# Will this change to a Trainium2 kernel pass its check?

The kernel runs 3 model parts in a row (switch, bloom560, glmedge) on the 8 cores of one Trainium2 chip. It is written with Tile and Bass and kept as a source tree under src/, which a build step joins into one file. The check builds it, runs it in the instruction-level simulator with the race detector on, and compares the outputs with a reference. The source before the change passes.

## The change

~~~diff
--- a/src/bloom560/sections.py
+++ b/src/bloom560/sections.py
@@ -32,11 +32,11 @@
         biases = prepare.biases(k)
         warm(k, 3, 9)
         after(k, k.nc.sync, "zall2_1")
-        load.load_up(k, (6,))
+        load.load_up(k, (3, 4, 5, 6))
         k.dve.wait(k.nc.sync, biases)
         load.load_up(k, (2, 7))
         load.load_row_biases(k)
-        load.load_down(k, range(4))
+        load.load_down(k, range(3))
         attention.attention(k, biases)
 def feed(k):
     nc = k.nc
@@ -52,7 +52,7 @@
         warm(k, 2, 7)
         arrived, *ticks = outproj.project(k)
         k.pe.wait(nc.sync, arrived)
-        late = load.load_down(k, range(4, 8))
+        late = load.load_down(k, range(3, 8))
         k.pe.wait(nc.sync, ticks[1])
         loaded = glm_load.load_gate_up(k) | {"g": gain}
         ready = outproj.norm(k, ticks)
--- a/src/switch/attention.py
+++ b/src/switch/attention.py
@@ -4,29 +4,28 @@
 class Attention(Units):
     units = [(0, i, 1024) for i in range(8)] + [(1, i, 1024) for i in range(4)]
     on_dve = (1, 3, 5, 7, 9)
-    def __init__(self, k, tokens, keys, queries, first_v, ones):
+    def __init__(self, k, tokens, keys, queries, ones):
         super().__init__(k)
         a = k.a
         self.key, self.v = a.k1, a.v1
         self.s, self.p, self.pt, self.nat, self.negm, self.rec, self.back = a.s1, a.p1, a.pt1, a.nat1, a.negm1, a.rec1, a.flip
         self.tokens, self.ones, self.ready = tokens, ones, {0: [*keys, queries]}
-        self.v0 = qkv.values(k, 0, first_v, ones)
-    def second_q(self):
-        self.q1 = qkv.project(self.k, qkv.Q, 1, self.tokens)
+    def first_v(self):
+        self.v0 = qkv.values(self.k, 0, qkv.project_v(self.k, 0, self.tokens, range(3, 4)), self.ones)
+    def second(self):
+        k = self.k
+        k.act.wait(k.nc.tensor, self.v0)
+        self.q1 = qkv.project(k, qkv.Q, 1, self.tokens)
+        self.ready[4] = [qkv.queries(k, 1, self.q1, on_act=True)]
     def second_v(self):
-        self.ready[4] = [qkv.queries(self.k, 1, self.q1, on_act=True)]
-        self.pv1 = qkv.project_v(self.k, 1, self.tokens, range(4))
-    def take_v(self):
         k = self.k
-        self.v1 = qkv.values(k, 1, self.pv1, self.ones)
+        self.v1 = qkv.values(k, 1, qkv.project_v(k, 1, self.tokens, range(4)), self.ones)
         k.act.wait(k.nc.vector, self.ready[4][0][1])
         self.qb = qkv.query_b(k, self.q1)
         self.ready[8] = [(k.dve, self.qb)]
     def score(self, u):
         for counter, tick in self.ready.get(u, ()):
             counter.wait(self.k.nc.tensor, tick)
-        if u == 0:
-            self.k.act.wait(self.k.nc.tensor, self.v0)
         super().score(u)
     def turn(self, u):
         if u == 1:
@@ -49,5 +48,5 @@
         out = mix[0:64, :, 64 * g : 64 * g + 64] if g < 2 else mix[64:128, :, bass.ds(self.k.half * 64, 64)]
         return out.rearrange("p s (b j) -> p b s j", b=2), turned.rearrange("p (b s j) -> p b s j", b=2, s=8)
     def run(self):
-        super().run({0: self.second_q, 1: self.second_v, 2: self.take_v})
+        super().run({0: self.first_v, 1: self.second, 2: self.second_v})
 
--- a/src/switch/outproj.py
+++ b/src/switch/outproj.py
@@ -13,8 +13,7 @@
     for lo, hi in WIDE:
         for r in range(8):
             last = nc.tensor.matmul(a.ps[:, lo:hi], a.got1[:, r, :], a.wo1[:, r, lo:hi], start=False, stop=r == 7)
-            if r == 7 or not ticks:
-                ticks.append(k.pe(last))
+        ticks.append(k.pe(last))
     return ticks
 def select(k, ticks):
     nc, a, pe, act, dve = k.nc, k.a, k.pe, k.act, k.dve
--- a/src/switch/qkv.py
+++ b/src/switch/qkv.py
@@ -32,19 +32,20 @@
     a, v = k.a, k.nc.vector
     k.pe.wait(v, projected)
     return k.dve(v.tensor_scalar_mul(tiles(a.qb1[:], back=True), natural(a.ps[:, bass.ds(k.half * 512 + 3072, 512)]), a.sides[:, 1:2]))
+VALUES = (7, 5)
 def project_v(k, n, tokens, parts):
     nc, a = k.nc, k.a
     for i in parts:
         at = 512 * n + 128 * i
         for t in range(KT):
             tokens.wait(nc.tensor, "out", n, t)
-            last = nc.tensor.matmul(a.bank(1 + 4 * n)[:, 128 * i : 128 * i + 128], a.h1t[:, t, at : at + 128], heads(k, V, t), start=t == 0, stop=t == KT - 1)
+            last = nc.tensor.matmul(a.bank(VALUES[n])[:, 128 * i : 128 * i + 128], a.h1t[:, t, at : at + 128], heads(k, V, t), start=t == 0, stop=t == KT - 1)
     return k.pe(last)
 def values(k, n, projected, ones):
     a, s = k.a, k.nc.scalar
     k.pe.wait(s, projected)
     k.pool.wait(s, ones)
-    v = a.bank(1 + 4 * n).rearrange("p (i c) -> p i c", i=4)
+    v = a.bank(VALUES[n]).rearrange("p (i c) -> p i c", i=4)
     for head, at in ((0, k.half_s * 64), (1, 64 - k.half_s * 64)):
         last = s.copy(a.v1[:, 4 * n : 4 * n + 4, head, 0:64], v[:, :, bass.ds(at, 64)])
     return k.act(last)
--- a/src/switch/sections.py
+++ b/src/switch/sections.py
@@ -22,9 +22,9 @@
         left_out = prepare.zero(k)
         got_x = front.load_x(k, 0)
         got_c = columns.direct(k, a.ga1, "switch_g_a", 6)
-        got_w = qkv.load_w(k, (qkv.K, qkv.Q))
+        got_w = qkv.load_w(k, (qkv.K,))
         got_x |= front.load_x(k, 1)
-        got_w |= qkv.load_w(k, (qkv.V,))
+        got_w |= qkv.load_w(k, (qkv.Q, qkv.V))
         k.find_index()
         got_b = load.load_bias(k)
         load.load_out_projection(k)
@@ -51,16 +51,20 @@
             x.scale(i)
             if i % 2:
                 x.turn(i // 2)
+        x.square(4)
         k.dve.wait(nc.vector, gain)
-        for b in range(3):
-            x.out(0, b)
-        landed(nc.tensor, *got_w.values())
+        x.out(0, 1)
+        x.square(5)
+        x.rstd(2)
+        x.out(0, 0)
+        x.out(0, 2)
+        landed(nc.tensor, got_w[qkv.K])
         first_k = qkv.project(k, qkv.K, 0, x)
+        landed(nc.tensor, got_w[qkv.Q])
         first_q = qkv.project(k, qkv.Q, 0, x)
-        for i in range(4, 8):
-            x.square(i)
-            if i % 2:
-                x.rstd(i // 2)
+        x.square(6)
+        x.square(7)
+        x.rstd(3)
         for i in range(4, 8):
             x.scale(i)
             if i % 2:
@@ -68,9 +72,10 @@
         keys = [qkv.keys(k, 0, first_k, on_act=True)]
         for b in range(3):
             x.out(1, b)
-        first_v = qkv.project_v(k, 0, x, range(1))
+        landed(nc.tensor, got_w[qkv.V])
+        qkv.project_v(k, 0, x, range(2))
         second_k = qkv.project(k, qkv.K, 1, x)
-        first_v = qkv.project_v(k, 0, x, range(1, 4))
+        qkv.project_v(k, 0, x, range(2, 3))
         k.dve.wait(nc.scalar, sides)
         queries = qkv.queries(k, 0, first_q, on_act=True)
         keys.append(qkv.keys(k, 1, second_k, on_act=False))
@@ -78,7 +83,7 @@
             nc.vector.wait_ge(*ticket)
         k.pool.wait(nc.vector, zeros)
         k.pool.wait(nc.tensor, late)
-        attention.Attention(k, x, keys, queries, first_v, ones).run()
+        attention.Attention(k, x, keys, queries, ones).run()
         warm(k, 0, 4)
 def dispatch(k):
     a = k.a
@@ -95,9 +100,7 @@
         k.dve(k.nc.vector.tensor_copy(a.gm1f[:], a.gm1[:]))
         outproj.begin(k)
         touch(k, pe="wo1", act="sent", dve="h1", bank=6)
-        arrived, *ticks = outproj.project(k)
-        k.pe.wait(k.nc.sync, arrived)
-        bloom_load.load_up(k, (0, 1))
+        ticks = outproj.project(k)
         outproj.select(k, ticks)
         finished(k, k.act, "sent")
         finished(k, k.dve, "sent")
@@ -120,7 +123,7 @@
         k.pe.wait(nc.sync, arrived)
         got_down = load.load_expert(k, "down")
         bloom_load.load_out_projection(k)
-        bloom_load.load_up(k, (3, 4, 5))
+        bloom_load.load_up(k, (0, 1))
         aside = prepare.alongside(k)
         hid = experts.gate_up(k, ready, aside)
         for _ in aside:
~~~

## Review

Nothing has been printed yet besides the change itself, which moves weight loads, PSUM banks and matmul order. Which files does the source tree hold, so that the placement of memory and the counters can be found?

~~~text
$ wc -l src/*
    1 src/NAME
   45 src/bloom560/attention.py
    4 src/bloom560/config.py
   24 src/bloom560/front.py
   36 src/bloom560/load.py
   35 src/bloom560/mlp.py
   52 src/bloom560/outproj.py
   23 src/bloom560/plan.py
   59 src/bloom560/prepare.py
   34 src/bloom560/qkv.py
   71 src/bloom560/sections.py
  206 src/build.py
   40 src/common/arena.py
   16 src/common/columns.py
   55 src/common/constants.py
   48 src/common/exchange.py
   26 src/common/kernel.py
   16 src/common/norm.py
   32 src/common/order.py
   92 src/common/softmax.py
   21 src/common/stream.py
   17 src/common/warm.py
    3 src/glmedge/config.py
   32 src/glmedge/front.py
   13 src/glmedge/load.py
   71 src/glmedge/mlp.py
   16 src/glmedge/plan.py
   23 src/glmedge/sections.py
   29 src/main.py
   32 src/schedule.py
   52 src/switch/attention.py
   12 src/switch/combine.py
    6 src/switch/config.py
   71 src/switch/experts.py
   48 src/switch/fallback.py
   54 src/switch/front.py
   22 src/switch/load.py
   53 src/switch/outproj.py
   43 src/switch/plan.py
   50 src/switch/qkv.py
   70 src/switch/route.py
  128 src/switch/sections.py
 1781 total
~~~

The tree holds 42 files, with src/switch/sections.py at 128 lines. Which order of loads, projections and waits does the unchanged src/switch/sections.py set, and which tiles does it name?

~~~text
$ cat -n src/switch/sections.py | sed -n '1,80p'
1	from src.bloom560 import load as bloom_load
2	from src.bloom560 import prepare
3	from src.common import columns, constants
4	from src.common.norm import LN_EXP
5	from src.common.order import finished, section
6	from src.common.stream import landed
7	from src.common.warm import touch, warm
8	from src.switch import attention, experts, front, load, outproj, qkv, route
9	def attend(k):
10	    nc, a = k.nc, k.a
11	    with section(
12	        k, "switch_attention",
13	        pe="ps ident zeros x1all h1t w_raw qa1 qb1 k1 p1 pt1 v1 nat1 flip",
14	        act="ps x1all junk_s r1 ga1f h1t qa1 k1 sides v1 s1 negm1 p1 pt1",
15	        dve="ps ga1 ga1f x1all junk_v r1 h1t side sides k1 qa1 qb1 bias_a bias_b s1 negm1 pt1 rec1 nat1 mix1",
16	        pool=constants.ALL + " gx2 bx2 wext2 v1 mix1",
17	    ):
18	        nc.scalar.preload_act_table_set(LN_EXP)
19	        ident, filled, late = constants.build(k)
20	        ones = k.pool(nc.gpsimd.memset(a.v1[:, :, :, 64:65], 1.0))
21	        zeros = k.pool(nc.gpsimd.memset(a.mix1[:], 0.0))
22	        left_out = prepare.zero(k)
23	        got_x = front.load_x(k, 0)
24	        got_c = columns.direct(k, a.ga1, "switch_g_a", 6)
25	        got_w = qkv.load_w(k, (qkv.K, qkv.Q))
26	        got_x |= front.load_x(k, 1)
27	        got_w |= qkv.load_w(k, (qkv.V,))
28	        k.find_index()
29	        got_b = load.load_bias(k)
30	        load.load_out_projection(k)
31	        load.load_own_tokens(k)
32	        route.load_gates(k)
33	        columns.direct(k, a.gm1, "switch_g_m", 6)
34	        load.load_expert(k, "gate")
35	        load.load_expert(k, "up")
36	        bloom_load.load_qkv(k, left_out)
37	        bloom_load.load_vectors(k)
38	        columns.load_turned(k)
39	        x = front.Tokens(k, got_x)
40	        sides = constants.sides(k, filled)
41	        k.pool.wait(nc.tensor, filled)
42	        warm(k, 3, 7)
43	        for i in range(4):
44	            x.square(i)
45	            if i % 2:
46	                x.rstd(i // 2)
47	        nc.vector.wait_ge(*got_c)
48	        gain = k.dve(nc.vector.tensor_copy(a.ga1f[:], a.ga1[:]))
49	        k.dve.wait(nc.scalar, gain)
50	        for i in range(4):
51	            x.scale(i)
52	            if i % 2:
53	                x.turn(i // 2)
54	        k.dve.wait(nc.vector, gain)
55	        for b in range(3):
56	            x.out(0, b)
57	        landed(nc.tensor, *got_w.values())
58	        first_k = qkv.project(k, qkv.K, 0, x)
59	        first_q = qkv.project(k, qkv.Q, 0, x)
60	        for i in range(4, 8):
61	            x.square(i)
62	            if i % 2:
63	                x.rstd(i // 2)
64	        for i in range(4, 8):
65	            x.scale(i)
66	            if i % 2:
67	                x.turn(i // 2)
68	        keys = [qkv.keys(k, 0, first_k, on_act=True)]
69	        for b in range(3):
70	            x.out(1, b)
71	        first_v = qkv.project_v(k, 0, x, range(1))
72	        second_k = qkv.project(k, qkv.K, 1, x)
73	        first_v = qkv.project_v(k, 0, x, range(1, 4))
74	        k.dve.wait(nc.scalar, sides)
75	        queries = qkv.queries(k, 0, first_q, on_act=True)
76	        keys.append(qkv.keys(k, 1, second_k, on_act=False))
77	        for ticket in got_b:
78	            nc.vector.wait_ge(*ticket)
79	        k.pool.wait(nc.vector, zeros)
80	        k.pool.wait(nc.tensor, late)
~~~

Where does the memory plan of the switch layer place the tiles that src/switch/sections.py names?

~~~text
$ cat -n src/switch/plan.py | sed -n '1,43p'
1	from src.common.arena import A0, BF, F32, I32, WD2, WU2, stack
2	from src.switch.config import SLOTS
3	E0 = WD2
4	N0 = WU2 + 37_376
5	PLAN = {
6	    **stack(E0, ("w_e_gate", [6, 1536], BF), ("w_e_up", [6, 1536], BF), ("w_e_down", [12, 768], BF), end=WU2),
7	    **stack(N0, ("w_raw", [3, 6, 192], BF)),
8	    **stack(N0 + 11_520, ("wo1", [8, 768], BF), end=WU2 + 65_536),
9	    **stack(WU2 + 28_672, ("xo", [768], BF)),
10	    **stack(WU2 + 30_720, ("bias_a", [1920], BF), ("bias_b", [1408], BF), end=N0),
11	    **stack(A0, ("x1all", [8, 768], BF), ("h1t", [6, 1024], BF)),
12	    **stack(A0, ("s1", [2, 1024], F32), ("p1", [2, 1024], BF), ("pt1", [2, 1024], BF), ("nat1", [4, 64], BF)),
13	    **stack(A0 + 24_576, ("qa1", [1024], BF), ("k1", [1024], BF), ("v1", [8, 2, 65], BF), ("qb1", [512], BF), ("mix1", [8, 128], BF), ("got1", [8, 128], BF)),
14	    **stack(
15	        A0 + 35_872,
16	        ("sel", [2, 128], BF), ("comb", [2, 128], BF), ("compact", [2, 256], BF), ("expand", [2, 2, 128], BF),
17	        ("sent_in", [2, 768], BF), ("back_in", [2, 768], BF),
18	    ),
19	    **stack(WU2 + 21_504, ("junk_v", [768], BF), ("junk_s", [768], BF)),
20	    **stack(
21	        A0,
22	        ("h1", [768], BF), ("sent", [2, 768], BF), ("hc", [6, SLOTS], BF), ("hid1", [12, 192], BF), ("eo", [2, 768], BF),
23	        ("back", [2, 768], BF), ("relu1", [2, SLOTS], F32), end=A0 + 22_016,
24	    ),
25	    **stack(
26	        A0 + 48_160,
27	        ("r1", [8], F32), ("negm1", [12], F32), ("rec1", [4], F32), ("rr", [8], F32), ("rhl", [2], BF), end=A0 + 48_640,
28	    ),
29	}
30	FALLBACK = stack(
31	    A0 + 18_912,
32	    ("fh", [768], BF), ("ft", [6, 128], BF), ("facc", [768], F32), ("fw", [2, 6, 128], BF), ("fd", [768], BF), ("frelu", [128], F32),
33	    ("fhid", [128], BF), ("fgate", [1], F32), ("fterm", [2, 768], BF), end=A0 + 35_872,
34	)
35	ROUTE = stack(
36	    WU2 + 61_184,
37	    ("count", [256], F32),
38	    ("pos16", [2, 16], F32),
39	    ("row16", [2], F32),
40	    ("counti", [256], I32),
41	    ("gown", [8], BF), ("gownf", [8], F32), ("gall", [8, 8], BF), ("mown", [8], BF), ("mall", [8, 8], BF), ("mine", [8], BF), ("mexp", [8, 16], BF),
42	    ("rank", [8], F32), ("val", [2, 2], F32), ("nrow", [2], F32), ("nrowb", [2], BF), ("cnt", [64], F32), ("selg", [2, 128], BF), ("ncmax", [12], F32), ("flag", [2], I32), end=WU2 + 65_536,
43	)
~~~

The change uses VALUES banks 7 and 5 in place of banks 1 and 5. Which banks do project, keys, queries and query_b in src/switch/qkv.py read and write?

~~~text
$ cat -n src/switch/qkv.py | sed -n '1,50p'
1	import concourse.bass as bass
2	from src.common.kernel import ACTF
3	from src.switch.config import KT
4	Q, K, V = range(3)
5	def natural(half):
6	    return half.rearrange("p (i t q) -> p t q i", i=4, q=32)
7	def tiles(half, back=False):
8	    x = half.rearrange("p (t u) -> p t u", t=4)
9	    return (x[:, :, ::-1] if back else x).rearrange("p t (q i) -> p t q i", i=4)
10	def load_w(k, names):
11	    a, ins = k.a, k.ins
12	    return {m: k.stream.load(a.w_raw, a.w_raw[:, m, :, :], ins[f"switch_w_{'qkv'[m]}"][:, :].rearrange("(p k) c -> p k c", p=128)) for m in names}
13	def heads(k, m, t):
14	    return k.a.w_raw[:, m, t, bass.ds(k.half_t * 64, 128)]
15	def project(k, m, n, tokens):
16	    nc, a = k.nc, k.a
17	    for t in range(KT):
18	        tokens.wait(nc.tensor, "out", n, t)
19	        last = nc.tensor.matmul(a.bank({Q: 6, K: 2}[m] + n), heads(k, m, t), a.h1t[:, t, 512 * n : 512 * n + 512], start=t == 0, stop=t == KT - 1)
20	    return k.pe(last)
21	def keys(k, n, projected, on_act):
22	    nc, out, in_ = k.nc, tiles(k.a.k1[:, 512 * n : 512 * n + 512]), natural(k.a.bank(2 + n))
23	    eng, c, copy = (nc.scalar, k.act, nc.scalar.copy) if on_act else (nc.vector, k.dve, nc.vector.tensor_copy)
24	    k.pe.wait(eng, projected)
25	    return c, c(copy(out, in_))
26	def queries(k, n, projected, on_act):
27	    nc, out, in_, own = k.nc, tiles(k.a.qa1[:, 512 * n : 512 * n + 512], back=True), natural(k.a.bank(6 + n)), k.a.sides[:, 0:1]
28	    eng, c = (nc.scalar, k.act) if on_act else (nc.vector, k.dve)
29	    k.pe.wait(eng, projected)
30	    return c, c(eng.activation(out, in_, ACTF.Copy, scale=own) if on_act else eng.tensor_scalar_mul(out, in_, own))
31	def query_b(k, projected):
32	    a, v = k.a, k.nc.vector
33	    k.pe.wait(v, projected)
34	    return k.dve(v.tensor_scalar_mul(tiles(a.qb1[:], back=True), natural(a.ps[:, bass.ds(k.half * 512 + 3072, 512)]), a.sides[:, 1:2]))
35	def project_v(k, n, tokens, parts):
36	    nc, a = k.nc, k.a
37	    for i in parts:
38	        at = 512 * n + 128 * i
39	        for t in range(KT):
40	            tokens.wait(nc.tensor, "out", n, t)
41	            last = nc.tensor.matmul(a.bank(1 + 4 * n)[:, 128 * i : 128 * i + 128], a.h1t[:, t, at : at + 128], heads(k, V, t), start=t == 0, stop=t == KT - 1)
42	    return k.pe(last)
43	def values(k, n, projected, ones):
44	    a, s = k.a, k.nc.scalar
45	    k.pe.wait(s, projected)
46	    k.pool.wait(s, ones)
47	    v = a.bank(1 + 4 * n).rearrange("p (i c) -> p i c", i=4)
48	    for head, at in ((0, k.half_s * 64), (1, 64 - k.half_s * 64)):
49	        last = s.copy(a.v1[:, 4 * n : 4 * n + 4, head, 0:64], v[:, :, bass.ds(at, 64)])
50	    return k.act(last)
~~~

The change alters the hook list of Attention.run and drops the wait on v0 in score. What does the unchanged src/switch/attention.py do in order?

~~~text
$ cat -n src/switch/attention.py | sed -n '1,52p'
1	import concourse.bass as bass
2	from src.common.softmax import Units
3	from src.switch import qkv
4	class Attention(Units):
5	    units = [(0, i, 1024) for i in range(8)] + [(1, i, 1024) for i in range(4)]
6	    on_dve = (1, 3, 5, 7, 9)
7	    def __init__(self, k, tokens, keys, queries, first_v, ones):
8	        super().__init__(k)
9	        a = k.a
10	        self.key, self.v = a.k1, a.v1
11	        self.s, self.p, self.pt, self.nat, self.negm, self.rec, self.back = a.s1, a.p1, a.pt1, a.nat1, a.negm1, a.rec1, a.flip
12	        self.tokens, self.ones, self.ready = tokens, ones, {0: [*keys, queries]}
13	        self.v0 = qkv.values(k, 0, first_v, ones)
14	    def second_q(self):
15	        self.q1 = qkv.project(self.k, qkv.Q, 1, self.tokens)
16	    def second_v(self):
17	        self.ready[4] = [qkv.queries(self.k, 1, self.q1, on_act=True)]
18	        self.pv1 = qkv.project_v(self.k, 1, self.tokens, range(4))
19	    def take_v(self):
20	        k = self.k
21	        self.v1 = qkv.values(k, 1, self.pv1, self.ones)
22	        k.act.wait(k.nc.vector, self.ready[4][0][1])
23	        self.qb = qkv.query_b(k, self.q1)
24	        self.ready[8] = [(k.dve, self.qb)]
25	    def score(self, u):
26	        for counter, tick in self.ready.get(u, ()):
27	            counter.wait(self.k.nc.tensor, tick)
28	        if u == 0:
29	            self.k.act.wait(self.k.nc.tensor, self.v0)
30	        super().score(u)
31	    def turn(self, u):
32	        if u == 1:
33	            self.k.act.wait(self.k.nc.tensor, self.v1)
34	        super().turn(u)
35	    def mix(self, u):
36	        if u == 0:
37	            self.k.act.wait(self.k.nc.tensor, self.v1)
38	            self.k.dve.wait(self.k.nc.tensor, self.qb)
39	        super().mix(u)
40	    def q(self, head, tile):
41	        return (self.k.a.qb1 if head else self.k.a.qa1)[:, 128 * tile : 128 * tile + 128]
42	    def bias(self, head, tile, n):
43	        table, at = (self.k.a.bias_b, 128 * (3 - tile)) if head else (self.k.a.bias_a, 128 * (7 - tile))
44	        return table[:, at : at + n]
45	    def weights(self, p, j):
46	        return p[:, 512 * (j // 4) + j % 4 : 512 * (j // 4) + 512 : 4]
47	    def sent(self, g, turned):
48	        mix = self.k.a.mix1
49	        out = mix[0:64, :, 64 * g : 64 * g + 64] if g < 2 else mix[64:128, :, bass.ds(self.k.half * 64, 64)]
50	        return out.rearrange("p s (b j) -> p b s j", b=2), turned.rearrange("p (b s j) -> p b s j", b=2, s=8)
51	    def run(self):
52	        super().run({0: self.second_q, 1: self.second_v, 2: self.take_v})
~~~

Attention extends Units, whose run takes a hook list. Which banks do score, softmax, turn and mix in src/common/softmax.py use?

~~~text
$ cat -n src/common/softmax.py | sed -n '1,80p'
1	from src.common.arena import BF
2	from src.common.kernel import ACTF, ALU, chain
3	NARROW = ((slice(0, 65), slice(0, 64), 64), (slice(65, 130), slice(0, 64), 64))
4	WIDE = ((slice(0, 128), slice(0, 64), 64), (slice(2, 130), slice(63, 127), 127))
5	class Units:
6	    key = v = s = p = pt = nat = negm = rec = back = None
7	    units = on_dve = ()
8	    columns = NARROW
9	    def __init__(self, k):
10	        self.k, self.t = k, {}
11	    def score(self, u):
12	        k, nc, (head, tile, n) = self.k, self.k.nc, self.units[u]
13	        if u >= 2:
14	            k.dve.wait(nc.tensor, self.t["max", u - 2])
15	        out = k.a.bank(2 * (u % 2), 2)
16	        for x in range(0, n, 512):
17	            last = nc.tensor.matmul(out[:, x : min(n, x + 512)], self.q(head, tile), self.key[:, x : min(n, x + 512)], start=True, stop=True)
18	        self.t["score", u] = k.pe(last)
19	    def maximum(self, u):
20	        k, v, (head, tile, n) = self.k, self.k.nc.vector, self.units[u]
21	        k.pe.wait(v, self.t["score", u])
22	        if u >= 2:
23	            k.act.wait(v, self.t["exp", u - 2])
24	        self.t["max", u] = k.dve(v.tensor_tensor_reduce(
25	            out=self.s[:, u % 2, 0:n], in0=k.a.bank(2 * (u % 2), 2)[:, 0:n], in1=self.bias(head, tile, n), scale=-1.0, scalar=3.0e38,
26	            op0=ALU.add, op1=ALU.min, accum_out=self.negm[:, u : u + 1],
27	        ))
28	    def exp(self, u):
29	        k, s, n = self.k, self.k.nc.scalar, self.units[u][2]
30	        k.dve.wait(s, self.t["max", u])
31	        if u >= 2:
32	            k.pe.wait(s, self.t["turn", u - 2])
33	        self.t["exp", u] = k.act(s.activation(self.p[:, u % 2, 0:n], self.s[:, u % 2, 0:n], ACTF.Exp, bias=self.negm[:, u : u + 1], scale=-1.0))
34	    def turn(self, u):
35	        k, nc, n = self.k, self.k.nc, self.units[u][2]
36	        k.act.wait(nc.tensor, self.t["exp", u])
37	        if u >= 2:
38	            counter, tick = self.t["copy", u - 2]
39	            counter.wait(nc.tensor, tick)
40	        for j in range(n // 128):
41	            last = nc.tensor.transpose(k.a.bank(4 + u % 2, dtype=BF)[:, 128 * j : 128 * j + 128], self.weights(self.p[:, u % 2, :], j), k.a.ident[:])
42	        self.t["turn", u] = k.pe(last)
43	    def copy(self, u):
44	        k, nc, n = self.k, self.k.nc, self.units[u][2]
45	        eng, c, copy = (nc.vector, k.dve, nc.vector.tensor_copy) if u in self.on_dve else (nc.scalar, k.act, nc.scalar.copy)
46	        k.pe.wait(eng, self.t["turn", u])
47	        if u >= 2:
48	            k.pe.wait(eng, self.t["mix", u - 2])
49	        self.t["copy", u] = c, c(copy(self.pt[:, u % 2, 0:n], k.a.bank(4 + u % 2, dtype=BF)[:, 0:n]))
50	    def mix(self, u):
51	        k, nc, (head, _, n) = self.k, self.k.nc, self.units[u]
52	        counter, tick = self.t["copy", u]
53	        counter.wait(nc.tensor, tick)
54	        if u % 4 == 0 and u >= 8:
55	            k.dve.wait(nc.tensor, self.t["sent", u // 4 - 2])
56	        taken = self.columns[head][0]
57	        out, v = k.a.bank(6 + u // 4 % 2)[:, 128 * (u % 4) :][:, 0 : taken.stop - taken.start], self.v[:].rearrange("p j h e -> p j (h e)")
58	        self.t["mix", u] = k.pe(chain(nc, out, ((self.pt[:, u % 2, 128 * j : 128 * j + 128], v[:, j, taken]) for j in range(n // 128))))
59	    def normalize(self, g):
60	        k, v, (_, own, total) = self.k, self.k.nc.vector, self.columns[self.units[4 * g][0]]
61	        out = k.a.bank(6 + g % 2).rearrange("p (u e) -> p u e", u=4)
62	        k.pe.wait(v, self.t["mix", 4 * g + 3])
63	        k.dve.wait(v, k.dve(v.reciprocal(self.rec[:, 0:4], out[:, :, total])))
64	        self.t["nat", g] = k.dve(v.tensor_tensor(self.nat[:], out[:, :, own], self.rec[:, 0:4].unsqueeze(2).broadcast_to([128, 4, 64]), op=ALU.mult))
65	    def send(self, g):
66	        k, nc = self.k, self.k.nc
67	        k.dve.wait(nc.tensor, self.t["nat", g])
68	        turned = k.a.bank(6 + g % 2, dtype=BF)[0:64, 0:512]
69	        for u in range(4):
70	            last = nc.tensor.transpose(turned[:, 128 * u : 128 * u + 128], self.nat[:, u, :], self.back[:])
71	        k.pe.wait(nc.vector, k.pe(last))
72	        out, in_ = self.sent(g, turned)
73	        self.t["sent", g] = k.dve(nc.vector.tensor_copy(out, in_))
74	    def run(self, beside=None):
75	        n = len(self.units)
76	        for step in range(n + 5):
77	            if step < n:
78	                self.score(step)
79	                self.maximum(step)
80	            if 1 <= step <= n:
~~~

The change reorders square, rstd and out calls on Tokens. What do these calls in src/switch/front.py write, on which engine, and which ticks do they need?

~~~text
$ cat -n src/switch/front.py | sed -n '1,54p'
1	from src.common.arena import BF
2	from src.common.kernel import ACTF
3	from src.common.norm import mean_square
4	from src.switch.config import D, EPS, KT
5	TURNED = (0, 4, 5)
6	def load_x(k, half):
7	    x, got = k.ins["switch_x"][512 * half : 512 * half + 512, :].rearrange("(p i) f -> p i f", i=4), {}
8	    for i in (0, 2):
9	        ticket = k.stream.load(k.a.x1all, k.a.x1all[:, 4 * half + i : 4 * half + i + 2, :], x[:, i : i + 2, :])
10	        got |= {4 * half + i: ticket, 4 * half + i + 1: ticket}
11	    return got
12	class Tokens:
13	    def __init__(self, k, got):
14	        self.k, self.got, self.ticks = k, got, {}
15	    def wait(self, engine, *key):
16	        counter, tick = self.ticks[key]
17	        counter.wait(engine, tick)
18	    def square(self, i):
19	        nc, a = self.k.nc, self.k.a
20	        eng, c, junk = (nc.scalar, self.k.act, a.junk_s) if i % 2 else (nc.vector, self.k.dve, a.junk_v)
21	        eng.wait_ge(*self.got[i])
22	        if i >= 2:
23	            self.wait(eng, "square", i - 2)
24	        self.ticks["square", i] = c, c(mean_square(nc, eng, junk[:], a.x1all[:, i, :], D, a.r1[:, i : i + 1]))
25	    def rstd(self, j):
26	        a, s, act = self.k.a, self.k.nc.scalar, self.k.act
27	        r = a.r1[:, 2 * j : 2 * j + 2]
28	        for i in (2 * j, 2 * j + 1):
29	            self.wait(s, "square", i)
30	        act.wait(s, act(s.activation(r, r, ACTF.Ln, bias=EPS)))
31	        self.ticks["rstd", j] = act, act(s.activation(r, r, ACTF.Exp, scale=-0.5))
32	    def scale(self, i):
33	        x, v = self.k.a.x1all[:, i, :], self.k.nc.vector
34	        self.wait(v, "rstd", i // 2)
35	        self.ticks["scale", i] = self.k.dve, self.k.dve(v.tensor_scalar_mul(x, x, self.k.a.r1[:, i : i + 1]))
36	    def turn(self, j):
37	        a, nc, n = self.k.a, self.k.nc, j // 2
38	        for i in (2 * j, 2 * j + 1):
39	            self.wait(nc.tensor, "scale", i)
40	        for c in range(KT):
41	            if j == 2:
42	                self.wait(nc.tensor, "out", 0, c | 1)
43	            for i in (2 * j, 2 * j + 1):
44	                at = 512 * (c % 2) + 128 * (i % 4)
45	                last = nc.tensor.transpose(a.bank(TURNED[c // 2], dtype=BF)[:, at : at + 128], a.x1all[:, i, c::KT], a.ident[:])
46	            if j % 2 and c % 2:
47	                self.ticks["turned", n, c // 2] = self.k.pe, self.k.pe(last)
48	    def out(self, n, b):
49	        a, nc = self.k.a, self.k.nc
50	        eng, counter = (nc.scalar, self.k.act) if b == 1 else (nc.vector, self.k.dve)
51	        self.wait(eng, "turned", n, b)
52	        for c in (2 * b, 2 * b + 1):
53	            out, in_, g = a.h1t[:, c, 512 * n : 512 * n + 512], a.bank(TURNED[b], dtype=BF)[:, 512 * (c % 2) :][:, 0:512], a.ga1f[:, c : c + 1]
54	            self.ticks["out", n, c] = counter, counter(eng.activation(out, in_, ACTF.Copy, scale=g) if b == 1 else eng.tensor_scalar_mul(out, in_, g))
~~~

src/switch/plan.py shows pt1 laid over h1t. Hazards: pt1 over h1t, banks 5 and 7, load tickets, wd2_3. What order does Units.run give the hooks?

~~~text
$ cat -n src/common/softmax.py | sed -n '74,92p'
74	    def run(self, beside=None):
75	        n = len(self.units)
76	        for step in range(n + 5):
77	            if step < n:
78	                self.score(step)
79	                self.maximum(step)
80	            if 1 <= step <= n:
81	                self.exp(step - 1)
82	            if 2 <= step <= n + 1:
83	                self.turn(step - 2)
84	                self.copy(step - 2)
85	            if 3 <= step <= n + 2:
86	                self.mix(step - 3)
87	            if step % 4 == 3 and step >= 7:
88	                self.normalize(step // 4 - 1)
89	            if step % 4 == 0 and step >= 8:
90	                self.send(step // 4 - 2)
91	            if step in (beside or {}):
92	                beside[step]()
~~~

The load of wd2_3 moves into the late set of feed in src/bloom560/sections.py. Does src/bloom560/mlp.py wait on each ticket of late before it reads wd2_3, or does it name fixed chunks?

~~~text
$ cat -n src/bloom560/mlp.py | sed -n '1,35p'
1	from src.bloom560.config import FT, KT
2	from src.bloom560.outproj import HALVES, row_bias
3	from src.common.columns import turned
4	from src.common.kernel import ACTF
5	def up(k, ready):
6	    nc, a, pe, act, s = k.nc, k.a, k.pe, k.act, k.nc.scalar
7	    ticks = []
8	    for g in range(FT // 4):
9	        bank = a.bank(3 + g % 4)
10	        if g >= 4:
11	            act.wait(nc.tensor, ticks[g - 4])
12	        for m in range(4 * g, 4 * g + 4):
13	            for t in range(KT):
14	                if g == 0:
15	                    ready[t][0].wait(nc.tensor, ready[t][1])
16	                w = getattr(a, f"wu2_{t}")
17	                last = nc.tensor.matmul(bank[:, 128 * (m % 4) : 128 * (m % 4) + 128], w[:, 128 * m : 128 * m + 128], a.h3t[:, t, :], start=t == 0, stop=t == KT - 1)
18	        pe.wait(s, pe(last))
19	        for m in range(4 * g, 4 * g + 4):
20	            last = s.activation(a.hid2[:, m, :], bank[:, 128 * (m % 4) : 128 * (m % 4) + 128], ACTF.Gelu_apprx_tanh, bias=turned(a, "bloom560_b_up", m))
21	        ticks.append(act(last))
22	    return ticks
23	def down(k, ticks, late):
24	    nc, a = k.nc, k.a
25	    done = []
26	    for lo, hi in HALVES:
27	        row_bias(k, 1, lo)
28	        for m in range(FT):
29	            k.act.wait(nc.tensor, ticks[m // 4])
30	            if lo == 0 and m % 4 == 0 and m // 4 in late:
31	                nc.tensor.wait_ge(*late[m // 4])
32	            w = getattr(a, f"wd2_{m // 4}")
33	            last = nc.tensor.matmul(a.ps[:, lo:hi], a.hid2[:, m, :], w[:, m % 4, lo:hi], start=False, stop=m == FT - 1, skip_group_check=True)
34	        done.append(k.pe(last))
35	    return done
~~~

mlp.down waits on late for a chunk that lies in it. Units.run gives hook 2 after turn 0 and copy 0, so project_v of half 1 follows turn 0 on PE, while pt1 row 0 and h1t row 0 both start at A0+12288. Hazards of sharing bytes turn on the uses of the tiles h1t and pt1. Does a grep over src/ show any further reader, writer or wait of h1t and pt1 beyond the lines already read?

~~~text
$ grep -rnE 'h1t|pt1\b|\.pt\b' src
src/bloom560/attention.py:11:        self.s, self.p, self.pt, self.nat, self.negm, self.rec, self.back = a.s2, a.p2, a.pt2, a.nat2, a.negm2, a.rec2, a.ident
src/switch/sections.py:13:        pe="ps ident zeros x1all h1t w_raw qa1 qb1 k1 p1 pt1 v1 nat1 flip",
src/switch/sections.py:14:        act="ps x1all junk_s r1 ga1f h1t qa1 k1 sides v1 s1 negm1 p1 pt1",
src/switch/sections.py:15:        dve="ps ga1 ga1f x1all junk_v r1 h1t side sides k1 qa1 qb1 bias_a bias_b s1 negm1 pt1 rec1 nat1 mix1",
src/switch/front.py:53:            out, in_, g = a.h1t[:, c, 512 * n : 512 * n + 512], a.bank(TURNED[b], dtype=BF)[:, 512 * (c % 2) :][:, 0:512], a.ga1f[:, c : c + 1]
src/switch/plan.py:11:    **stack(A0, ("x1all", [8, 768], BF), ("h1t", [6, 1024], BF)),
src/switch/plan.py:12:    **stack(A0, ("s1", [2, 1024], F32), ("p1", [2, 1024], BF), ("pt1", [2, 1024], BF), ("nat1", [4, 64], BF)),
src/switch/attention.py:11:        self.s, self.p, self.pt, self.nat, self.negm, self.rec, self.back = a.s1, a.p1, a.pt1, a.nat1, a.negm1, a.rec1, a.flip
src/switch/qkv.py:19:        last = nc.tensor.matmul(a.bank({Q: 6, K: 2}[m] + n), heads(k, m, t), a.h1t[:, t, 512 * n : 512 * n + 512], start=t == 0, stop=t == KT - 1)
src/switch/qkv.py:41:            last = nc.tensor.matmul(a.bank(1 + 4 * n)[:, 128 * i : 128 * i + 128], a.h1t[:, t, at : at + 128], heads(k, V, t), start=t == 0, stop=t == KT - 1)
src/common/softmax.py:49:        self.t["copy", u] = c, c(copy(self.pt[:, u % 2, 0:n], k.a.bank(4 + u % 2, dtype=BF)[:, 0:n]))
src/common/softmax.py:58:        self.t["mix", u] = k.pe(chain(nc, out, ((self.pt[:, u % 2, 128 * j : 128 * j + 128], v[:, j, taken]) for j in range(n // 128))))
~~~

The pt1 and h1t lines show no wait of copy 0 other than turn 0. Does the run report the access of copy 0 to pt1 against the h1t reads of the last values projection?

## Verdict

1. The change moves project_v of half 1 from hook 1 to hook 2 of Units.run. softmax.py lines 82 to 92 issue turn(0) and copy(0) at step 2 before that step's hook.
2. Bytes: plan.py lines 11 and 12 stack from A0. x1all takes 8*768*2 = 12288, so h1t row 0 starts at A0+12288 with 1024*2 = 2048 bytes. s1 takes 2*1024*4 = 8192 and p1 2*1024*2 = 4096, so pt1 row 0 covers the same 2048 bytes.
3. Before, project_v preceded turn(0) on PE, so the wait of copy(0) on that tick covered the h1t reads. Now copy(0), on ACT because 0 is not in on_dve, waits for turn(0) alone (softmax.py lines 46 to 48), while PE reads h1t row 0, columns 512 to 1023, afterwards. Nothing orders the pair. copy(1) is covered: turn(1) waits for v1.
4. Bank 7: second waits for v0 before Q1; mix(0) waits for v1 and qb. Bank 5: turn(1) waits for v1; earlier readers are covered by the out ticks. Bank 1 no longer holds values.
5. w_raw: landed precedes K, Q and V. wd2_3: mlp.py line 31 waits for its ticket.
6. wu2 loads: their order across sections was not traced; open, likely harmless.
7. Step 3 weighs most: data race.

Forecast: data race.

## The check

~~~text
tile_stack_switch_bloom560_glmedge.py: 40 modules, 1618 lines
E   concourse.bass_interp.WorkerRaceCondition: Worker process crashed during simulation: 1 (exit code 1), 2 (exit code 1), 3 (exit code 1), 4 (exit code 1), 5 (exit code 1), 6 (exit code 1), 7 (exit code 1), 8 (exit code 1)
E   Worker 1 raised bass_rust.RaceCondition: Single-core race (core 0)
E   WRITE(timed_kernel/pt1_122) without proper synchronization with prior op READ(timed_kernel/h1t_119) which is PE instruction #118, but this WRITE is only synchronized with PE instructions through #117.
E   Prior Instruction I-640 :  PE Matmult out=[dt.float32@ps_set+2560:[[4096, 128], [1, 128]]] in=[dt.bfloat16@timed_kernel/w_raw_113_set:R[PE_tmp_7337][[3456, 128], [1, 128]], dt.bfloat16@timed_kernel/h1t_119_set+512:[[6144, 128], [1, 128]]] start_tensor_calc=True stop_tensor_calc=False tile_size=(128, 128) tile_position=(0, 0)  layer=timed_kernel
E   Current Instruction I-639 : ACT TensorCopy wait:S[pe]>=17 out=[dt.bfloat16@timed_kernel/pt1_122_set:[[2048, 128], [1, 1024]]] in=[dt.bfloat16@ps_set+4096:[[8192, 128], [1, 1024]]]  update:S[act]++1 layer=timed_kernel
E   Prior READ AP: PhysicalAccessPattern(ap=[[6144, 128], [1, 128]], offset=512, dtype=dt.bfloat16, dynamic_ap_info=None, memref='timed_kernel/h1t_119', memsetref='timed_kernel/h1t_119_set', shape_register=None, bass_ap=None)
E   Current WRITE AP: PhysicalAccessPattern(ap=[[2048, 128], [1, 1024]], offset=0, dtype=dt.bfloat16, dynamic_ap_info=None, memref='timed_kernel/pt1_122', memsetref='timed_kernel/pt1_122_set', shape_register=None, bass_ap=None)
E   Shadow view of prior READ:255
E   Shadow view of current WRITE:289
E   Prior Instruction Traceback:
E     File "test_sim_stack_switch_bloom560_glmedge.py", line 1161, in test_tile_stack_switch_bloom560_glmedge
E       _rtest()
E     File "test_sim_stack_switch_bloom560_glmedge.py", line 867, in test_tile_stack_switch_bloom560_glmedge
E       _ret = tile_stack_switch_bloom560_glmedge_kernel(tc, ins, outs)
E     File "src/main.py:29, in tile_stack_switch_bloom560_glmedge_kernel
E       schedule__run(k)
E     File "src/schedule.py:10, in schedule__run
E       switch_sections__attend(k)
E     File "src/switch/sections.py:86, in switch_sections__attend
E       switch_attention__Attention(k, x, keys, queries, ones).run()
E     File "src/switch/attention.py:51, in run
E       super().run({0: self.first_v, 1: self.second, 2: self.second_v})
E     File "src/common/softmax.py:92, in run
E       beside[step]()
E     File "src/switch/attention.py:22, in second_v
E       self.v1 = switch_qkv__values(k, 1, switch_qkv__project_v(k, 1, self.tokens, range(4)), self.ones)
E     File "src/switch/qkv.py:42, in switch_qkv__project_v
E       last = nc.tensor.matmul(a.bank(switch_qkv__VALUES[n])[:, 128 * i : 128 * i + 128], a.h1t[:, t, at : at + 128], switch_qkv__heads(k, switch_qkv__V, t), start=t == 0, stop=t == switch_config__KT - 1)
E   Current Instruction Traceback:
E     File "test_sim_stack_switch_bloom560_glmedge.py", line 1161, in test_tile_stack_switch_bloom560_glmedge
E       _rtest()
E     File "test_sim_stack_switch_bloom560_glmedge.py", line 867, in test_tile_stack_switch_bloom560_glmedge
E       _ret = tile_stack_switch_bloom560_glmedge_kernel(tc, ins, outs)
E     File "src/main.py:29, in tile_stack_switch_bloom560_glmedge_kernel
E       schedule__run(k)
E     File "src/schedule.py:10, in schedule__run
E       switch_sections__attend(k)
E     File "src/switch/sections.py:86, in switch_sections__attend
E       switch_attention__Attention(k, x, keys, queries, ones).run()
E     File "src/switch/attention.py:51, in run
...
E     File "src/common/softmax.py:49, in copy
E       self.t["copy", u] = c, c(copy(self.pt[:, u % 2, 0:n], k.a.bank(4 + u % 2, dtype=common_arena__BF)[:, 0:n]))
E   caused by RuntimeError: in instruction I-639: OpDebugInfo(OpDebugInfoData { op_name: None, tensorizer_id: None, filename: Some("tile_stack_switch_bloom560_glmedge.py"), lineno: Some(408), bass_funcname: Some("common_softmax__Units.copy"), kernel_name: Some("test_tile_stack_switch_bloom560_glmedge:timed_kernel"), 
E   (The other workers' errors are in this exception's `raised`, and on stderr.)
1 failed
~~~

## Finding the cause

The run confirmed the race of copy 0 writing pt1 with a PE read of h1t, one PE instruction past turn 0. Which exact lines does the changed src/switch/attention.py hold for second_v and turn?

~~~text
$ cat -n src/switch/attention.py | sed -n '1,52p'
1	import concourse.bass as bass
2	from src.common.softmax import Units
3	from src.switch import qkv
4	class Attention(Units):
5	    units = [(0, i, 1024) for i in range(8)] + [(1, i, 1024) for i in range(4)]
6	    on_dve = (1, 3, 5, 7, 9)
7	    def __init__(self, k, tokens, keys, queries, ones):
8	        super().__init__(k)
9	        a = k.a
10	        self.key, self.v = a.k1, a.v1
11	        self.s, self.p, self.pt, self.nat, self.negm, self.rec, self.back = a.s1, a.p1, a.pt1, a.nat1, a.negm1, a.rec1, a.flip
12	        self.tokens, self.ones, self.ready = tokens, ones, {0: [*keys, queries]}
13	    def first_v(self):
14	        self.v0 = qkv.values(self.k, 0, qkv.project_v(self.k, 0, self.tokens, range(3, 4)), self.ones)
15	    def second(self):
16	        k = self.k
17	        k.act.wait(k.nc.tensor, self.v0)
18	        self.q1 = qkv.project(k, qkv.Q, 1, self.tokens)
19	        self.ready[4] = [qkv.queries(k, 1, self.q1, on_act=True)]
20	    def second_v(self):
21	        k = self.k
22	        self.v1 = qkv.values(k, 1, qkv.project_v(k, 1, self.tokens, range(4)), self.ones)
23	        k.act.wait(k.nc.vector, self.ready[4][0][1])
24	        self.qb = qkv.query_b(k, self.q1)
25	        self.ready[8] = [(k.dve, self.qb)]
26	    def score(self, u):
27	        for counter, tick in self.ready.get(u, ()):
28	            counter.wait(self.k.nc.tensor, tick)
29	        super().score(u)
30	    def turn(self, u):
31	        if u == 1:
32	            self.k.act.wait(self.k.nc.tensor, self.v1)
33	        super().turn(u)
34	    def mix(self, u):
35	        if u == 0:
36	            self.k.act.wait(self.k.nc.tensor, self.v1)
37	            self.k.dve.wait(self.k.nc.tensor, self.qb)
38	        super().mix(u)
39	    def q(self, head, tile):
40	        return (self.k.a.qb1 if head else self.k.a.qa1)[:, 128 * tile : 128 * tile + 128]
41	    def bias(self, head, tile, n):
42	        table, at = (self.k.a.bias_b, 128 * (3 - tile)) if head else (self.k.a.bias_a, 128 * (7 - tile))
43	        return table[:, at : at + n]
44	    def weights(self, p, j):
45	        return p[:, 512 * (j // 4) + j % 4 : 512 * (j // 4) + 512 : 4]
46	    def sent(self, g, turned):
47	        mix = self.k.a.mix1
48	        out = mix[0:64, :, 64 * g : 64 * g + 64] if g < 2 else mix[64:128, :, bass.ds(self.k.half * 64, 64)]
49	        return out.rearrange("p s (b j) -> p b s j", b=2), turned.rearrange("p (b s j) -> p b s j", b=2, s=8)
50	    def run(self):
51	        super().run({0: self.first_v, 1: self.second, 2: self.second_v})
~~~

The result block named core 0 and left out the other workers' text. Which RaceCondition lines does the whole check log hold, and do they all name pt1 and h1t?

~~~text
$ grep -rnE 'RaceCondition|without proper synchronization' check.log
33:bass_rust.RaceCondition: Single-core race (core 6)
103:bass_rust.RaceCondition: Single-core race (core 2)
173:bass_rust.RaceCondition: Single-core race (core 1)
243:bass_rust.RaceCondition: Single-core race (core 5)
313:bass_rust.RaceCondition: Single-core race (core 3)
383:bass_rust.RaceCondition: Single-core race (core 4)
453:bass_rust.RaceCondition: Single-core race (core 7)
523:bass_rust.RaceCondition: Single-core race (core 0)
589:E   concourse.bass_interp.WorkerRaceCondition: Worker process crashed during simulation: 1 (exit code 1), 2 (exit code 1), 3 (exit code 1), 4 (exit code 1), 5 (exit code 1), 6 (exit code 1), 7 (exit code 1), 8 (exit code 1)
590:E   Worker 1 raised bass_rust.RaceCondition: Single-core race (core 0)
591:E   WRITE(timed_kernel/pt1_122) without proper synchronization with prior op READ(timed_kernel/h1t_119) which is PE instruction #118, but this WRITE is only synchronized with PE instructions through #117.
~~~

The log's grep shows a RaceCondition on each of the eight cores and names the pair, pt1 written and h1t read, once, for core 0; the file shows project_v of half 1 inside second_v at line 22. Does the kernel pass when that projection is issued ahead of turn 0 on PE?

RaceCondition names the ACT copy into pt1 at src/common/softmax.py line 49, ordered with PE only through instruction 117, and the PE matmul 118 at src/switch/qkv.py line 42, which reads h1t. src/switch/plan.py lines 11 and 12 put pt1 row 0 on the bytes of h1t row 0. At step 2 Units.run issues turn(0), then copy(0), which waits for the tick of turn(0), and only then the hook second_v, whose project_v reads half 1 of h1t. The change set this off by moving project_v of half 1 from hook 1 to hook 2, in second_v at src/switch/attention.py line 22. Issuing it on PE just before turn(0), after score(2), puts its reads under the wait that copy(0) already has.

~~~diff
--- a/src/switch/attention.py
+++ b/src/switch/attention.py
@@ -19,7 +19,7 @@
         self.ready[4] = [qkv.queries(k, 1, self.q1, on_act=True)]
     def second_v(self):
         k = self.k
-        self.v1 = qkv.values(k, 1, qkv.project_v(k, 1, self.tokens, range(4)), self.ones)
+        self.v1 = qkv.values(k, 1, self.pv1, self.ones)
         k.act.wait(k.nc.vector, self.ready[4][0][1])
         self.qb = qkv.query_b(k, self.q1)
         self.ready[8] = [(k.dve, self.qb)]
@@ -28,6 +28,8 @@
             counter.wait(self.k.nc.tensor, tick)
         super().score(u)
     def turn(self, u):
+        if u == 0:
+            self.pv1 = qkv.project_v(self.k, 1, self.tokens, range(4))
         if u == 1:
             self.k.act.wait(self.k.nc.tensor, self.v1)
         super().turn(u)
~~~

The race between pt1 and h1t disappears, because the last h1t read then precedes turn(0) on PE and copy(0) waits for that tick. The check likely passes; the open point is the moved weight loads, whose order across sections no line read so far has decided.

~~~text
tile_stack_switch_bloom560_glmedge.py: 40 modules, 1620 lines
Relative error of output 0 in the simulator: 4.361e-03
Relative error of output 1 in the simulator: 7.084e-03
Relative error of output 2 in the simulator: 8.276e-03
1 passed
~~~

The fix was run again with one part left out at a time (lines of the changed kernel):
- src/switch/attention.py:22: needed; without it: E   concourse.bass_interp.WorkerRaceCondition: Worker process crashed during simulation: 1 (exit code 1), 2 (exit code 1), 3 (exit code 1), 4 (exit code 1), 5 (exit code 1), 6 (exit code 1), 7 (exit c
- src/switch/attention.py:31: needed; without it: E   AttributeError: 'switch_attention__Attention' object has no attribute 'pv1'

## Why

In src/switch/plan.py, row 0 of pt1 lies on the bytes of row 0 of h1t. The change moved project_v of half 1 from hook 1 to hook 2 of Units.run in src/common/softmax.py, where step 2 issues turn(0) and copy(0) before its hook. The ACT copy(0), which writes pt1, waited for the PE tick of turn(0), while that projection's PE matmuls reading h1t came after it. All eight cores raised a RaceCondition; the text printed for core 0 names this pair, the write ordered through PE instruction 117, the read being 118. With project_v issued just before turn(0) instead, the check passed.

Here copy(0) held where every h1t read of the half-1 values projection preceded turn(0) on PE, and raced where those reads followed turn(0) with no added wait.

Read before the verdict: src/switch/sections.py:1-80, src/switch/plan.py:1-43, src/switch/qkv.py:1-50, src/switch/attention.py:1-52, src/common/softmax.py:1-80, src/switch/front.py:1-54, src/common/softmax.py:74-92, src/bloom560/mlp.py:1-35.
